# Will this change to a Trainium2 kernel pass its check?

The kernel runs 3 model parts in a row (persimmon, moonl, qwen317) on the 8 cores of one Trainium2 chip. It is written with Tile and Bass and kept as a source tree under src/, which a build step joins into one file. The check builds it, runs it in the instruction-level simulator with the race detector on, and compares the outputs with a reference. The source before the change passes.

## The change

~~~diff
--- a/src/common/exchange.py
+++ b/src/common/exchange.py
@@ -38,7 +38,7 @@
         for lo, hi, tile in chunks:
             last = ex.gather(tile[:], own[:, lo * n : hi * n])
     return chunks, last
-def to_rank0(ctx, stream, pieces, whole, behind=None, then=lambda: None):
+def to_rank0(ctx, stream, pieces, whole, behind=None, own=lambda: None, then=lambda: None):
     tc = ctx.tc
     with tc.collective(replica_groups=GROUP, shared_outs=[whole], sems=1, stream=stream) as cc:
         (got,) = cc.sems
@@ -52,22 +52,23 @@
             else:
                 total = sum(bin(get_cc_xor_peer_info(arm.logical + r, r).peer_dma_mask).count("1") for r in range(1, CORES))
                 cc.wait_entry_barrier(synchronizes=[whole])
-                for slot, mine in pieces:
-                    sent.append(ctx.nc.gpsimd.dma_start(out=slot(0), in_=mine))
+                own()
                 cc.wait_inc(got, total * len(pieces), acquire=[whole])
                 then()
             for send in sent if behind is not None else ():
                 order.after(ctx, send, behind, "others have the DMA engines")
 def publish(ctx, name, n, y, blocks, behind=None):
-    count = sum(hi - lo for lo, hi in blocks)
-    whole, at, pieces, stores = ctx.nc.dram_tensor(f"whole_{name}", [count, CORES, OWN, y.shape[-1]], BF), 0, [], []
+    count, half = sum(hi - lo for lo, hi in blocks), y.shape[-1] // 2
+    whole, at, pieces, own, stores = ctx.nc.dram_tensor(f"whole_{name}", [count, CORES, OWN, y.shape[-1]], BF), 0, [], [], []
     for lo, hi in blocks:
-        part = whole[at : at + hi - lo]
-        one = hi - lo == 1
-        pieces.append((lambda rank, part=part, one=one: part[0, rank] if one else part[:, rank], y[OWN * lo : OWN * hi, :]))
-        out, rows, half = ctx.outs[n][128 * lo : 128 * hi, :], part.rearrange("i r j f -> (i r j) f"), y.shape[-1] // 2
-        stores += [(out[:, a : a + half], rows[:, a : a + half]) for a in (0, half)]
+        part, mine = whole[at : at + hi - lo], y[OWN * lo : OWN * hi, :]
+        one, out = hi - lo == 1, ctx.outs[n][128 * lo : 128 * hi, :].rearrange("(i r j) f -> i r j f", r=CORES, j=OWN)
+        pieces.append((lambda rank, part=part, one=one: part[0, rank] if one else part[:, rank], mine))
+        own.append((out[0, 0] if one else out[:, 0], mine))
+        for cols in (slice(0, half), slice(half, 2 * half)):
+            stores.append(tuple(t[:, 1:, :, cols].rearrange("i r j f -> i (r j) f") for t in (out, part)))
         at += hi - lo
     flat = whole[:, :, :, :].rearrange("i r j f -> (i r j) f")
-    to_rank0(ctx, f"publish_{name}", pieces, flat, behind, lambda: [ctx.nc.sync.dma_start(out=out, in_=in_) for out, in_ in stores])
+    copy = lambda pairs: [ctx.nc.sync.dma_start(out=out, in_=in_) for out, in_ in pairs]
+    to_rank0(ctx, f"publish_{name}", pieces, flat, behind, lambda: copy(own), lambda: copy(stores))
 
--- a/src/common/places.py
+++ b/src/common/places.py
@@ -49,7 +49,7 @@
     "k_past": (4, A + 10, W + 106.5, W + 84, W + 110.5), "v_past": (16, W),
     "q_kT": (8, W + 16, A + 24), "q_w_qkv": (16, W + 60), "q_w_o": (8, W + 76),
     "q_x_own": (0.75, A + 9.25), "q_mine": (1 / 32, A + 9), "q_xT_own": (0.375, W + 119), "q_xT": _const(4000, 3072), "q_yT": (0.375, W + 119.5),
-    "q_sqT": (3, W + 121), "q_h": (3, W + 31), "q_part": (1, W + 35), "q_arrived": (8, W + 36), "q_y2": (1, W + 44), "q_one": (0.125, W + 45),
+    "q_sqT": (3, W + 121), "q_h": (4, W + 31), "q_part": (1, W + 35), "q_arrived": (8, W + 36), "q_y2": (1, W + 44), "q_one": (0.125, W + 45),
     "q_qk": (1, W + 45.125), "q_u": (1, W + 46.125), "q_t": (1, W + 28), "q_sq2": (1, W + 29), "q_qkv": (0.75, W + 30),
     "q_qm": (1, A + 10), "q_p": (1, A + 11), "q_pT": (1, A + 12), "q_dot": (0.5, A + 13), "q_fresh": (0.0625, A + 13.5),
     "q_mix": (0.1875, A + 13.625),
--- a/src/qwen317/heads.py
+++ b/src/qwen317/heads.py
@@ -2,11 +2,10 @@
 from src.common.arena import Banks
 from src.common.types import ACT, ALU, BF, F32
 from src.qwen317 import config as c
-from src.qwen317.take import BLOCKS
 def project(ctx, plan):
     ps = Banks(ctx, "q_qkv", [4]).next([c.ROWS, 4, c.HEAD], F32)
     for k in range(c.KT):
-        ctx.nc.tensor.matmul(ps[:], plan.h[:, k % BLOCKS, :], plan.w_qkv[:, k, :], start=k == 0, stop=k == c.KT - 1)
+        ctx.nc.tensor.matmul(ps[:], plan.h[:, k, :], plan.w_qkv[:, k, :], start=k == 0, stop=k == c.KT - 1)
     return ps
 def norm_and_turn(ctx, plan, ps):
     nc, one = ctx.nc, plan.one
--- a/src/qwen317/loads.py
+++ b/src/qwen317/loads.py
@@ -70,7 +70,4 @@
             lo, other = 64 * half, 64 - 64 * half
             nc.vector.scalar_tensor_tensor(plan.table[:, n, 1, lo : lo + 64], raw[:, 1, lo : lo + 64], factor * (2 * half - 1),
                                            raw[:, 2 + n, other : other + 64], ALU.mult, ALU.mult)
-def gain(ctx, plan):
-    for k in range(c.KT):
-        ctx.nc.vector.tensor_scalar_mul(plan.w_qkv[:, k, :], plan.w_qkv[:, k, :], ctx.const.col("qwen317_g_a", k))
 
--- a/src/qwen317/out.py
+++ b/src/qwen317/out.py
@@ -6,6 +6,9 @@
 HALF = 256
 def _quarters():
     return [(a, half, slice(16 - 16 * half, 48 - 16 * half)) for half in range(2) for a in range(4)]
+def prepare(ctx, plan):
+    plan.parts = ctx.tile("q_arrived", [P, CORES, HALF], BF)
+    ctx.nc.gpsimd.memset(plan.parts[:], 0.0)
 def begin(ctx, plan, y1):
     plan.part_ps = Banks(ctx, "q_o", [3]).next([P, HALF], F32)
     for a, half, window in _quarters():
@@ -19,18 +22,17 @@
             lo, at = 512 * a + HALF * half, window.start + 32 * d
             nc.tensor.matmul(ps[32 * a : 32 * a + 32, :], plan.mix[:, at : at + 32], plan.w_o[:, d, lo : lo + HALF],
                              start=False, stop=d == 1 and half == 1)
-    part = ctx.tile("q_part", [P, HALF], BF)
-    nc.scalar.copy(part[:], ps[:])
-    plan.parts = ctx.tile("q_arrived", [P, CORES, HALF], BF)
-    exchange.gather(ctx, "out", plan.parts[:], part[:])
+    plan.part = ctx.tile("q_part", [P, HALF], BF)
+    nc.scalar.copy(plan.part[:], ps[:])
+    exchange.to_rank0(ctx, "out", [(lambda rank: plan.parts[:, rank, :], plan.part[:])], plan.parts[:])
 def store(ctx, plan):
     nc = ctx.nc
     y = Banks(ctx, "q_y2", [0]).next([P, HALF], F32)
     for r in range(CORES):
-        nc.tensor.matmul(y[:], ctx.const.ident[:], plan.parts[:, r, :], start=r == 0, stop=r == CORES - 1)
+        nc.tensor.matmul(y[:], ctx.const.ident[:], plan.parts[:, r, :] if r else plan.part[:], start=r == 0, stop=r == CORES - 1)
     y2 = ctx.tile("q_y2", [P, HALF], BF)
     nc.vector.tensor_copy(y2[:], y[:])
-    for n, (a, half, _) in enumerate(_quarters()):
-        lo, row = 512 * a + HALF * half, 32 * a + 16 * half
-        (nc.sync, nc.scalar)[n % 2].dma_start(out=ctx.outs[2][:, lo : lo + HALF], in_=y2[row : row + 16, :])
+    out = ctx.outs[2].rearrange("b (a h c) -> a h b c", a=4, h=2)
+    for lo, queue in ((0, nc.sync), (2, nc.scalar)):
+        queue.dma_start(out=out[lo : lo + 2], in_=y2[32 * lo : 32 * lo + 64, :])
 
--- a/src/qwen317/take.py
+++ b/src/qwen317/take.py
@@ -22,19 +22,19 @@
     nc.vector.scalar_tensor_tensor(own[:], ps[:], 0.5, plan.residual[:], ALU.mult, ALU.add)
     plan.arrived = exchange.gather(ctx, "take", plan.xT[:], own[:].rearrange("p k b -> p (k b)"))
 def total(ctx, plan):
-    nc, n, half = ctx.nc, BLOCKS * c.BATCH, BLOCKS // 2
+    nc, n = ctx.nc, BLOCKS * c.BATCH
     ps = Banks(ctx, "q_x", [4]).next([P, n], F32)
     for r in range(CORES):
         nc.tensor.matmul(ps[:], ctx.const.ident[:], plan.xT[:, r, :], start=r == 0, stop=r == CORES - 1)
     y = ctx.tile("q_yT", [P, n], BF)
-    plan.h, plan.squares = (ctx.tile(name, [P, BLOCKS, c.ROWS], BF) for name in ("q_h", "q_sqT"))
+    plan.h, plan.squares = ctx.tile("q_h", [P, c.KT, c.ROWS], BF), ctx.tile("q_sqT", [P, BLOCKS, c.ROWS], BF)
     nc.vector.tensor_copy(y[:], ps[:])
-    by_block = y[:].rearrange("p (k b) -> p k b", b=c.BATCH).unsqueeze(2)
-    spread = lambda tile, lo, hi: (tile[:, lo:hi, :].rearrange("p k (r b) -> p k r b", b=c.BATCH),
-                                   by_block[:, lo:hi].broadcast_to([P, hi - lo, c.ROWS // c.BATCH, c.BATCH]))
-    for lo in (0, half):
-        nc.vector.tensor_copy(*spread(plan.h, lo, lo + half))
-    nc.scalar.activation(*spread(plan.squares, 0, BLOCKS), ACT.Square)
+    by_block, times = y[:].rearrange("p (k b) -> p k b", b=c.BATCH), c.ROWS // c.BATCH
+    for k in range(c.KT):
+        nc.vector.tensor_scalar_mul(plan.h[:, k, :].rearrange("p (r b) -> p r b", b=c.BATCH),
+                                    by_block[:, k % BLOCKS, :].unsqueeze(1).broadcast_to([P, times, c.BATCH]), ctx.const.col("qwen317_g_a", k))
+    nc.scalar.activation(plan.squares[:].rearrange("p k (r b) -> p k r b", b=c.BATCH),
+                         by_block.unsqueeze(2).broadcast_to([P, BLOCKS, times, c.BATCH]), ACT.Square)
 def norm(ctx, plan):
     nc, sums = ctx.nc, Banks(ctx, "q_ss", [5]).next([c.ROWS, 1], F32)
     one = plan.one = ctx.tile("q_one", [c.ROWS, 32], F32)
--- a/src/schedule.py
+++ b/src/schedule.py
@@ -81,6 +81,7 @@
         q_loads.turn_keys(ctx, after, quarter, keys[quarter], ring)
     ctx.stage()
     take.prepare(ctx, after, plan.x3_hi, plan.x3_lo)
+    out.prepare(ctx, after)
     ctx.stage()
     ctx.stream.hold(plan.hg_arrived)
     exchange.publish(ctx, "0", 0, plan.y0, [(0, p.TILES)], plan.hg_arrived)
@@ -94,7 +95,6 @@
     m_down.begin(ctx, before)
     with ctx.tc.manual_schedule(engines=ENGINES):
         take.part(ctx, plan, before.hid, before.w_down)
-        q_loads.gain(ctx, plan)
         m_down.tile(ctx, before, 4)
         m_down.tile(ctx, before, 0)
         take.total(ctx, plan)
~~~

## Review

The change resizes q_h in src/common/places.py; this read asks which byte ranges the tiles near q_h and q_arrived take.

~~~text
$ cat -n src/common/places.py | sed -n '1,80p'
1	SBUF_KB = 207.5
2	W, A = 16.5, 145.0
3	def _const(byte, size):
4	    return (size / 1024, byte / 1024)
5	CONST = {
6	    "ident": _const(0, 256), "mask": _const(256, 256), "ones": _const(512, 256), "pick": _const(768, 32),
7	    "first_rows": _const(8096, 4096),
8	    "vec": _const(800, 480), "eps": (32 / 1024, 1280 / 1024, 1312 / 1024), "own16": _const(1344, 32), "own": _const(1376, 192),
9	    "source": _const(9248, 96), "vec_rows": _const(1632, 256), "vec_raw": _const(1888, 256), "pick_i": _const(2848, 1152),
10	    "stats": (160 / 1024, *((2144 + 160 * i) / 1024 for i in range(4))),
11	    "rows": _const(4000, 4096),
12	    "x_own": _const(8096, 4096),
13	    "q_raw": _const(8096, 1024), "own_row": _const(9120, 64), "head": _const(9184, 32), "head_block": _const(9216, 32),
14	    "table": _const(12192, 3072), "swing": _const(15264, 1536),
15	    "m_turn_k": _const(12192, 512), "m_turn_q": _const(12704, 512), "m_cs": _const(13216, 256),
16	    "q_table": _const(13472, 2048), "of_batch": _const(15520, 1024),
17	}
18	PERSIMMON = {
19	    "w_qk_in": (4, *(W + 24 + 4 * n for n in range(4))), "w_v_in": (4, W + 40, W + 44), "w_qkv": (24, W),
20	    "w_o": (16, *(W + 24 + 16 * a for a in range(4))),
21	    "w_up": (16, *(W + 88.5 + 16 * m for m in range(2))),
22	    "w_down": (8, W, W + 8, W + 16, W + 120.5),
23	    "h": (24, A), "b_qkv": (1.5, A + 59.5), "bias": (1.5, W + 124.5), "moments": (1 / 32, 1568 / 1024, 1600 / 1024, 2784 / 1024, 2816 / 1024), "b_col": (1, A + 57),
24	    "x_half": (2, W + 88.5, W + 90.5), "x": (4, *(W + 92.5 + 4 * i for i in range(5))), "n1": (4, *(W + 112.5 + 4 * i for i in range(3))),
25	    "qT": (6, A + 24), "kT": (3, A + 30), "v": (3, A + 33), "sq": (2, A + 36), "qn": (2, A + 38, A + 40), "turned": (1, A + 42, A + 43),
26	    "tmp": (2, A + 44), "p": (1.5, A + 47, A + 48.5, A + 50), "pT": (1.5, A + 51.5, A + 53, A + 54.5),
27	    "one": (1 / 32, *(A + 56 + i / 32 for i in range(15))), "mix_out": (3, A + 56.5), "mix_in": (3, A + 59.5),
28	    "cs": (0.375, A + 46), "gain_swap": (0.125, A + 46.375), "gains": (0.25, A + 46.5), "gain_row": (0.25, A + 46.75),
29	    "shift": (1 / 32, A + 56.5 - 1 / 32), "minus_mean": (1 / 32, A + 46.75), "unit": (0.1875, A + 46.5), "shift_row": (0.75, W + 126.5),
30	    "sq2": (3, A + 51), "x1_hi": (3, A + 56.5), "x1_lo": (3, A + 32), "mean2": (0.375, A + 45), "root2": (0.375, A + 45.375),
31	    "x1": (8, A + 24), "h2": (3, A + 36), "h2_all": (9, A, A + 3, A + 9, A + 15),
32	    "hid": (12, A + 39), "relu": (1.5, A + 51, A + 52.5, A + 54), "y0": (4, A + 51),
33	    "part": (6, A + 56, A + 32), "arrived": (6, *(A + 6 * a for a in range(4))),
34	}
35	MOONL = {
36	    "m_w_q": (54, W + 24), "m_w_kv": (10.5, W + 78),
37	    "m_w_lift": (18, W + 88.5), "m_w_kT": (9, W + 106.5),
38	    "m_w_o": (12, W, W + 12, A + 39),
39	    "m_w_gu": (24, W + 24), "m_w_down": (12, W + 48),
40	    "m_n1": (3, W + 115.5), "m_h": (2, W + 118.5), "m_lat_own": (1, W + 120.5), "m_lat": (5, A), "m_latT": (5, A + 5),
41	    "m_qT": (2, A + 10), "m_rot": (1.5, A + 12), "m_t1": (3, A + 13.5), "m_t2": (3, W + 121.5), "m_rotT": (1, W + 124.5),
42	    "m_qL": (5.75, A + 32), "m_p": (1.25, A + 56, A + 57.25, A + 58.5), "m_pT": (2, A + 18, A + 20), "m_mixL": (5.75, A + 24),
43	    "m_mixT": (2, A + 30), "m_one": (1 / 32, *(A + 55 + i / 32 for i in range(16))), "m_sq": (1, A + 38),
44	    "m_x3": (6, A + 32), "m_h3": (2, A), "m_sqT": (2, A + 2), "m_x3_hi": (2, A + 4), "m_x3_lo": (2, A + 6), "m_root": (0.5, A + 8), "m_h3_all": (7.5, W + 88.5, W + 91, W + 96),
45	    "m_hid": (5, A + 44), "m_th": (1.25, A + 10, A + 11.25), "m_gate": (1.25, A + 12.5, A + 13.75),
46	    "m_part": (3, W + 103.5, W + 88.5, A + 55, A + 58, W + 91.5), "m_arrived": (3, A, A + 3, A + 6, A + 16, A + 19), "m_y1": (3, W + 116),
47	}
48	QWEN = {
49	    "k_past": (4, A + 10, W + 106.5, W + 84, W + 110.5), "v_past": (16, W),
50	    "q_kT": (8, W + 16, A + 24), "q_w_qkv": (16, W + 60), "q_w_o": (8, W + 76),
51	    "q_x_own": (0.75, A + 9.25), "q_mine": (1 / 32, A + 9), "q_xT_own": (0.375, W + 119), "q_xT": _const(4000, 3072), "q_yT": (0.375, W + 119.5),
52	    "q_sqT": (3, W + 121), "q_h": (3, W + 31), "q_part": (1, W + 35), "q_arrived": (8, W + 36), "q_y2": (1, W + 44), "q_one": (0.125, W + 45),
53	    "q_qk": (1, W + 45.125), "q_u": (1, W + 46.125), "q_t": (1, W + 28), "q_sq2": (1, W + 29), "q_qkv": (0.75, W + 30),
54	    "q_qm": (1, A + 10), "q_p": (1, A + 11), "q_pT": (1, A + 12), "q_dot": (0.5, A + 13), "q_fresh": (0.0625, A + 13.5),
55	    "q_mix": (0.1875, A + 13.625),
56	}
57	PLACES = CONST | PERSIMMON | MOONL | QWEN
~~~

The change adds out.prepare and drops q_loads.gain in src/schedule.py; this read asks what order of stages and streams comes ahead of those lines.

~~~text
$ cat -n src/schedule.py | sed -n '1,80p'
1	from concourse import mybir
2	from src.common import exchange, warm
3	from src.common.arena import Banks
4	from src.common.types import ENGINES
5	from src.moonl import attention as m_attention
6	from src.moonl import down as m_down
7	from src.moonl import latent
8	from src.moonl import loads as m_loads
9	from src.moonl import oproj as m_oproj
10	from src.moonl import query
11	from src.moonl import up as m_up
12	from src.moonl.plan import Plan as Moonl
13	from src.persimmon import attention, down, heads, ln1, ln2, loads, oproj, up
14	from src.persimmon import config as p
15	from src.persimmon.plan import Plan as Persimmon
16	from src.qwen317 import attention as q_attention
17	from src.qwen317 import heads as q_heads
18	from src.qwen317 import loads as q_loads
19	from src.qwen317 import out, take
20	from src.qwen317.plan import Plan as Qwen
21	def persimmon(ctx, plan, after):
22	    loads.x(ctx, plan, (0,), 2)
23	    loads.x(ctx, plan, (1,))
24	    loads.vectors(ctx, plan)
25	    loads.qkv(ctx, plan)
26	    loads.x(ctx, plan, (2, 3, 4, 5))
27	    heads.load_rows(ctx, plan)
28	    ctx.const.first(ctx)
29	    loads.biases(ctx, plan)
30	    loads.own_rows(ctx, plan)
31	    ctx.const.load_later(ctx)
32	    loads.o(ctx, plan)
33	    attention.run(ctx, plan, oproj.begin(ctx, plan))
34	    loads.up(ctx, plan)
35	    loads.down(ctx, plan)
36	    ctx.stage()
37	    ctx.const.later(ctx)
38	    oproj.receive(ctx, plan)
39	    ln2.run(ctx, plan)
40	    ctx.stream.hold(plan.hg_arrived)
41	    m_loads.q(ctx, after)
42	    up.run(ctx, plan)
43	    m_loads.lift(ctx, after)
44	    ctx.stage()
45	    m_loads.tables(ctx, after)
46	    q_loads.masks(ctx, later := Qwen())
47	    q_loads.tables(ctx, later)
48	    finish = down.run(ctx, plan, lambda a: moonl_begins(ctx, plan, after, a), lambda a: load_ahead(ctx, plan, after, a))
49	    ctx.stage()
50	    return finish, later
51	def load_ahead(ctx, before, plan, a):
52	    if a:
53	        ctx.stream.hold(before.sent[a])
54	        m_loads.o(ctx, plan, a - 1)
55	    if a == 1:
56	        m_loads.turn_lift(ctx, plan)
57	def moonl_begins(ctx, before, plan, a):
58	    plan.y0 = before.y
59	    if a < latent.CHUNKS:
60	        latent.squares(ctx, plan, a)
61	    if a == latent.CHUNKS - 1:
62	        latent.norm(ctx, plan)
63	def moonl(ctx, plan, after, finish_before):
64	    latent.turn_own(ctx, plan)
65	    latent.project(ctx, plan)
66	    with ctx.tc.manual_schedule(engines={mybir.EngineType.PE}):
67	        query.run(ctx, plan, lambda: latent.turn_all(ctx, plan))
68	        finish_before()
69	    ctx.stream.hold(plan.lat_arrived)
70	    keys = [q_loads.keys(ctx, quarter) for quarter in range(4)]
71	    m_loads.gate_up(ctx, plan)
72	    m_loads.down(ctx, plan)
73	    q_loads.weights(ctx, after, "q")
74	    m_attention.run(ctx, plan)
75	    m_attention.lift(ctx, plan)
76	    ctx.stage()
77	    m_oproj.run(ctx, plan)
78	    ctx.stage()
79	    ring = Banks(ctx, "kT", [2, 3])
80	    for quarter in range(4):
~~~

The table gives q_arrived W+36 to W+44 and m_w_gu W+24 to W+48, so the two places overlap. This read asks where out.prepare falls relative to the readers of m_w_gu.

~~~text
$ cat -n src/schedule.py | sed -n '76,150p'
76	    ctx.stage()
77	    m_oproj.run(ctx, plan)
78	    ctx.stage()
79	    ring = Banks(ctx, "kT", [2, 3])
80	    for quarter in range(4):
81	        q_loads.turn_keys(ctx, after, quarter, keys[quarter], ring)
82	    ctx.stage()
83	    take.prepare(ctx, after, plan.x3_hi, plan.x3_lo)
84	    ctx.stage()
85	    ctx.stream.hold(plan.hg_arrived)
86	    exchange.publish(ctx, "0", 0, plan.y0, [(0, p.TILES)], plan.hg_arrived)
87	    q_loads.weights(ctx, after, "kv")
88	    q_loads.values(ctx, after)
89	    q_loads.output(ctx, after)
90	    m_up.run(ctx, plan)
91	    ctx.stage()
92	def moonl_ends_and_qwen(ctx, before, plan):
93	    ctx.const.log_and_exp(ctx)
94	    m_down.begin(ctx, before)
95	    with ctx.tc.manual_schedule(engines=ENGINES):
96	        take.part(ctx, plan, before.hid, before.w_down)
97	        q_loads.gain(ctx, plan)
98	        m_down.tile(ctx, before, 4)
99	        m_down.tile(ctx, before, 0)
100	        take.total(ctx, plan)
101	        ps = q_heads.project(ctx, plan)
102	        take.norm(ctx, plan)
103	        q_heads.norm_and_turn(ctx, plan, ps)
104	        m_down.send(ctx, before, "m_down", (4, 0), ctx.trigger)
105	        m_down.tile(ctx, before, 1)
106	        m_down.send(ctx, before, "m_down_2", (1,))
107	        q_attention.queries(ctx, plan)
108	        last = m_down.collect(ctx, before, (4,))
109	        s = q_attention.scores(ctx, plan)
110	        q_attention.softmax(ctx, plan, s)
111	        last()
112	        m_down.tile(ctx, before, 2, ("act",))
113	        m_down.tile(ctx, before, 3, ("act",))
114	        m_down.send(ctx, before, "m_down_3", (2, 3))
115	        m_down.collect(ctx, before, (0, 1))()
116	        exchange.publish(ctx, "1_a", 1, before.y, [(0, 2), (4, 5)])
117	        out.begin(ctx, plan, before.y)
118	        q_attention.mix(ctx, plan)
119	        out.send(ctx, plan)
120	        m_down.collect(ctx, before, (2, 3))()
121	        exchange.publish(ctx, "1_b", 1, before.y, [(2, 4)])
122	        warm.pe(ctx, 8, before.w_down[:, 0, :512], 2)
123	        out.store(ctx, plan)
124	def run(ctx):
125	    first, second = Persimmon(), Moonl()
126	    finish, third = persimmon(ctx, first, second)
127	    moonl(ctx, second, third, finish)
128	    moonl_ends_and_qwen(ctx, second, third)
~~~

The first read gave q_h three KB at W+31; the change makes it four, ending where q_part begins at W+35. This listing asks where the places table is consumed and where a tile's slot is made.

~~~text
$ grep -rnE 'PLACES|def tile|def stage|def hold|release|\.free\(' src
src/main.py:8:def tile_stack_persimmon_moonl_qwen317_kernel(tc, ins, outs):
src/moonl/down.py:11:def tile(ctx, plan, i, engines=("act", "dve")):
src/common/ctx.py:10:    def tile(self, name, shape, dtype):
src/common/ctx.py:12:    def stage(self):
src/common/arena.py:2:from src.common.places import PLACES, SBUF_KB
src/common/arena.py:14:    def tile(self, name, shape, dtype):
src/common/arena.py:15:        size, *slots = PLACES[name]
src/common/stream.py:9:    def hold(self, wait):
src/common/places.py:57:PLACES = CONST | PERSIMMON | MOONL | QWEN
~~~

out.prepare would stand after take.prepare and before m_up.run, while m_w_gu at W+24 to W+48 may still be read. This read asks what the arena does when a new tile overlaps a live one.

~~~text
$ cat -n src/common/arena.py | sed -n '1,70p'
1	from contextlib import ExitStack
2	from src.common.places import PLACES, SBUF_KB
3	KB = 1024
4	BANK = 2 * KB
5	SIZE = {"bfloat16": 2, "float32": 4}
6	class Arena:
7	    def __init__(self, tc):
8	        self.stack, self.count, self.turns = ExitStack(), 0, {}
9	        self.sb = self.stack.enter_context(tc.sbuf_pool(name="arena", bufs=1))
10	        self.ps = self.stack.enter_context(tc.psum_pool(name="banks", bufs=1))
11	    def _tag(self, name):
12	        self.count += 1
13	        return f"{name}_{self.count}"
14	    def tile(self, name, shape, dtype):
15	        size, *slots = PLACES[name]
16	        turn = self.turns[name] = self.turns.get(name, -1) + 1
17	        offset, need = int(slots[turn % len(slots)] * KB), SIZE[dtype.name]
18	        for n in shape[1:]:
19	            need *= n
20	        assert need <= size * KB and offset + need <= SBUF_KB * KB and offset % 32 == 0, (name, need, size, offset)
21	        return self.sb.tile(shape, dtype, name=name, tag=self._tag(name), offset=offset)
22	    def bank(self, name, shape, dtype, bank):
23	        return self.ps.tile(shape, dtype, name=name, tag=self._tag(name), offset=bank * BANK)
24	    def close(self):
25	        self.stack.close()
26	class Banks:
27	    def __init__(self, ctx, name, banks):
28	        self.mem, self.name, self.banks, self.turn = ctx.mem, name, list(banks), 0
29	    def next(self, shape, dtype):
30	        bank = self.banks[self.turn % len(self.banks)]
31	        self.turn += 1
32	        return self.mem.bank(self.name, shape, dtype, bank)
~~~

The schedule places m_up.run after both prepare steps. This read asks how tile and stage work in the context.

~~~text
$ cat -n src/common/ctx.py | sed -n '1,50p'
1	from src.common.arena import Arena
2	from src.common.consts import Consts
3	from src.common.stream import Stream
4	class Ctx:
5	    def __init__(self, tc, ins, outs):
6	        self.tc, self.nc = tc, tc.nc
7	        self.ins, self.outs = {k: v[:] for k, v in ins.items()}, [v[:] for v in outs]
8	        self.mem, self.stream, self.flip = Arena(tc), Stream(self), 0
9	        self.const = Consts(self)
10	    def tile(self, name, shape, dtype):
11	        return self.mem.tile(name, shape, dtype)
12	    def stage(self):
13	        self.tc.no_sync_barrier()
14	    def turn(self):
15	        self.flip ^= 1
16	        return self.flip
~~~

The places table gives the name m_w_gu to W+24 to W+48. This listing asks who allocates it and who reads it, over the whole source.

~~~text
$ grep -rnE 'm_w_gu|m_w_down|q_arrived|q_h"|w_gu|g_a|m_w_q"|m_w_lift|turn_lift|to_rank0' src
src/qwen317/loads.py:75:        ctx.nc.vector.tensor_scalar_mul(plan.w_qkv[:, k, :], plan.w_qkv[:, k, :], ctx.const.col("qwen317_g_a", k))
src/qwen317/take.py:30:    plan.h, plan.squares = (ctx.tile(name, [P, BLOCKS, c.ROWS], BF) for name in ("q_h", "q_sqT"))
src/qwen317/out.py:24:    plan.parts = ctx.tile("q_arrived", [P, CORES, HALF], BF)
src/moonl/latent.py:22:    turn.with_gain(ctx, Banks(ctx, "m_turn", [6, 7]), plan.n1, lambda k: plan.h[:, k, :], "moonl_g_a")
src/moonl/up.py:25:                        last = nc.tensor.matmul(y[:], plan.w_gu[:, part, k, 128 * m : 128 * m + 128], h4[:, 4 * half : 4 * half + 4, k - lo, :],
src/moonl/up.py:30:        s.finish([plan.w_gu, *(h for _, _, h in plan.hg)], "full")
src/moonl/loads.py:9:    plan.w_q = ctx.tile("m_w_q", [P, c.KT, c.HEADS, c.HEAD_Q], BF)
src/moonl/loads.py:13:    plan.w_lift = ctx.tile("m_w_lift", [P, c.LT, c.HEADS, 256], BF)
src/moonl/loads.py:20:    plan.w_gu = ctx.tile("m_w_gu", [P, 2, c.KT, c.MY_HIDDEN], BF)
src/moonl/loads.py:21:    ctx.stream.load(plan.w_gu, *((plan.w_gu[:, n], ctx.ins[f"moonl_w_{name}"].rearrange("(k p) c -> p k c", p=P))
src/moonl/loads.py:24:    plan.w_down = ctx.tile("m_w_down", [P, c.HT, c.WIDTH], BF)
src/moonl/loads.py:41:def turn_lift(ctx, plan):
src/moonl/oproj.py:47:        plan.hg, plan.hg_arrived = gather_chunks(ctx, "m_norm", "m_h3_all", own[:].rearrange("p k t -> p (k t)"), n, CHUNKS)
src/schedule.py:40:    ctx.stream.hold(plan.hg_arrived)
src/schedule.py:56:        m_loads.turn_lift(ctx, plan)
src/schedule.py:85:    ctx.stream.hold(plan.hg_arrived)
src/schedule.py:86:    exchange.publish(ctx, "0", 0, plan.y0, [(0, p.TILES)], plan.hg_arrived)
src/schedule.py:93:    ctx.const.log_and_exp(ctx)
src/common/consts.py:4:ROWS = [("persimmon_g_a", 16), ("persimmon_b_a", 16)]
src/common/consts.py:5:LATER = [("moonl_g_a", 12)]
src/common/consts.py:6:BLOCKS = [("persimmon_g_m", 16), ("persimmon_b_m", 16), ("persimmon_b_up", 8), ("moonl_g_c", 3), ("moonl_g_m", 12), ("qwen317_g_a", 16)]
src/common/consts.py:26:    def log_and_exp(self, ctx):
src/common/consts.py:30:        self.log_and_exp(ctx)
src/common/places.py:36:    "m_w_q": (54, W + 24), "m_w_kv": (10.5, W + 78),
src/common/places.py:37:    "m_w_lift": (18, W + 88.5), "m_w_kT": (9, W + 106.5),
src/common/places.py:39:    "m_w_gu": (24, W + 24), "m_w_down": (12, W + 48),
src/common/places.py:52:    "q_sqT": (3, W + 121), "q_h": (3, W + 31), "q_part": (1, W + 35), "q_arrived": (8, W + 36), "q_y2": (1, W + 44), "q_one": (0.125, W + 45),
src/common/exchange.py:41:def to_rank0(ctx, stream, pieces, whole, behind=None, then=lambda: None):
src/common/exchange.py:72:    to_rank0(ctx, f"publish_{name}", pieces, flat, behind, lambda: [ctx.nc.sync.dma_start(out=out, in_=in_) for out, in_ in stores])
src/persimmon/ln2.py:49:        plan.hg, plan.hg_arrived = gather_chunks(ctx, "ln2", "h2_all", own[:].rearrange("p k t -> p (k t)"), n, CHUNKS)
src/persimmon/loads.py:13:    for n, name in enumerate(("g_a", "b_a")):
src/persimmon/qkv.py:11:        evac.copy(ctx, plan.w_qkv[:, lo:hi, k, :], raw(plan, part, k), ctx.const.col("persimmon_g_a", k), on=on)
~~~

The listing shows that up.py line 25 reads plan.w_gu and line 30 hands it to s.finish, both later in the program than the new memset. The sizes of m_w_gu depend on constants KT and MY_HIDDEN. This listing asks for the values in the config file of moonl.

~~~text
$ grep -rnE '^[A-Z_, ]+ =' src/moonl/config.py
2:TOKENS, WIDTH, HEADS, NOPE, ROT, LAT, HIDDEN = 640, 1536, 12, 128, 64, 384, 4096
3:HEAD_Q = NOPE + ROT
4:EPS = 1e-6
5:SCALE = 0.093819419
6:TILES = TOKENS // 128
7:KT = WIDTH // 128
8:LT = LAT // 128
9:PAIRS = HEADS // 2
10:MY_TOKENS = TILES * OWN
11:ROWS = PAIRS * OWN
12:MY_HIDDEN = HIDDEN // CORES
13:HT = MY_HIDDEN // 128
14:EIGHT = ("core_a", "core_b", "hbm")
15:SHARDS = {"moonl_w_gate": (None, EIGHT), "moonl_w_up": (None, EIGHT), "moonl_w_down": (EIGHT, None)}
~~~

The arena passes an offset to the pool with a fresh tag and bufs of one, with no check of overlap in arena.py. This listing asks where the documentation speaks of overlapping tiles, their release and deadlock.

~~~text
$ grep -rnE 'offset.*overlap|overlap.*(tile|slot|release)|deadlock|Deadlock' docs
(library or docs, not printed)
~~~

The values are KT 12 and MY_HIDDEN 512 (4096 over 8 cores), so m_w_gu fills W+24 to W+48. The listing pointed to 02-tile.md lines 48, 62 and 206; this read asks the rule for a tile still read after an overlapping one is written.

~~~text
$ cat -n docs/trainium-docs/programming-models/02-tile.md | sed -n '44,80p'
(library or docs, not printed)
~~~

Page lines 48 to 66 showed that, for SBUF or PSUM tiles placed by offset, the first write is held until each tile written before on the same bytes has been used for the last time, here by m_up's matmuls behind the stage at line 84. This listing asks what the barrier of ctx.stage does.

~~~text
$ grep -rnE no_sync_barrier lib/concourse
(library or docs, not printed)
~~~

The listing pointed to tile_rust.pyi lines 823 and 824. This read asks whether instructions written after the barrier can be scheduled before those written ahead of it.

~~~text
$ cat -n lib/concourse/tile_rust.pyi | sed -n '800,826p'
(library or docs, not printed)
~~~

The stub showed that, outside a tile_critical body, the barrier orders each engine's later instructions behind those traced earlier in its basic block, and adds no waits. If a strict barrier comes later, loops, branches and block() bodies behind that one lose this order, unless no_sync_barrier is called again. The memset and its stage, against m_up's reads of m_w_gu, now decide the case.

## Verdict

1. The change allocates q_arrived and clears it on gpsimd in out.prepare, directly behind take.prepare (schedule.py 83) and before ctx.stage() at line 84. Before, q_arrived was allocated in out.send, after m_up.run.
2. Bytes: q_arrived starts at W+36 KB and takes 8 * 256 * 2 = 4096 bytes, to W+40. m_w_gu starts at W+24 and takes 2 * 12 * 512 * 2 = 24576 bytes, to W+48. They overlap.
3. m_w_gu is written earlier (schedule.py 71, loads.py 20-21). Its reads are the matmuls at up.py 25, inside m_up.run (schedule.py 90); up.py 30 hands it to s.finish.
4. Under Tile's offset rule, the memset waits for the last use of m_w_gu, which is in m_up.
5. ctx.stage is no_sync_barrier (ctx.py 13), with the order that the stub gives it, and it stands between the memset and m_up.run. The memset needs m_up, and m_up must follow the barrier that follows the memset. This cycle weighs most and should fire in the build.
6. q_h: 4 KB from W+31 ends at W+35, where q_part starts, and q_part ends at W+36. No overlap there; earlier tenants were not traced further.
7. Left open: to_rank0's entry barrier against the memset on other cores, its count, the rank-0 stores in publish, the rearranged output and the gain's rounding. The count and the gain's rounding matter only if the build succeeds.

Forecast: deadlock.

## The check

~~~text
tile_stack_persimmon_moonl_qwen317.py: 46 modules, 1798 lines
E   concourse.bass_interp.DeadlockException: Deadlock detected!
E   Tile q_arrived_3928 (needed by I-3929, InstMemset from src/qwen317/out.py:11) is waiting for a slot of tag 'q_arrived_520' of pool 'arena' (bufs=1); live tiles on the bytes of that tag's free slots: m_w_gu_3264.
E   If tiles on the same bytes must be live at the same time, give one of them other bytes, for example with offset= or a larger ring window.
Core 0 deadlocked waiting for tile slot q_arrived_3928 (space=SB, bytes=524288, tag=Some("q_arrived_520_arena_95")) in I-3929
(cores stuck: [0]; every core's waits and its program are in check.log)
1 failed
~~~

## Finding the cause

The build did stop on that cycle: m_w_gu holds the bytes the memset of q_arrived needs. The table gives A+39 to A+51 to m_w_o's third slot; this read asks whether oproj.py holds its last readers, before the memset.

~~~text
$ cat -n src/moonl/oproj.py | sed -n '1,60p'
1	from src.common import norms
2	from src.common.arena import Banks
3	from src.common.exchange import gather_chunks
4	from src.common.types import ACT, ALU, BF, ENGINES, F32, P
5	from src.moonl import config as c
6	CHUNKS = (2, 4, 6)
7	STEP = 3
8	def blocks(ctx, plan, b):
9	    nc, n, y = ctx.nc, c.MY_TOKENS, ctx.mem.bank("m_x3T", [P, STEP, c.MY_TOKENS], F32, 4 + b)
10	    for a in range(STEP):
11	        m = STEP * b + a
12	        cols = slice(128 * (m % 4), 128 * (m % 4) + 128)
13	        nc.tensor.matmul(y[:, a, :], plan.y0[:n, 128 * m : 128 * m + 128], ctx.const.ident[:n, :n], start=True, stop=False)
14	        for k in range(c.KT):
15	            nc.tensor.matmul(y[:, a, :], plan.w_o[m // 4][:, k, cols], plan.mixT[:, k, :], start=False, stop=k == c.KT - 1)
16	    return y
17	def run(ctx, plan):
18	    nc, n, count = ctx.nc, c.MY_TOKENS, c.KT // STEP
19	    own, sq = ctx.tile("m_h3", [P, c.KT, n], BF), ctx.tile("m_sqT", [P, c.KT, n], BF)
20	    plan.x3_hi, plan.x3_lo = ctx.tile("m_x3_hi", [P, c.KT, n], BF), ctx.tile("m_x3_lo", [P, c.KT, n], BF)
21	    total, root = ctx.mem.bank("m_ss", [P, n], F32, 1), ctx.tile("m_root", [P, n], F32)
22	    gain = lambda m: ctx.const.col("moonl_g_m", m)
23	    def add_squares(b):
24	        for m in range(STEP * b, STEP * b + STEP):
25	            nc.tensor.matmul(total[:], ctx.const.ones[:], sq[:, m, :], start=m == 0, stop=m == c.KT - 1)
26	    def halve(b, y):
27	        part = slice(STEP * b, STEP * b + STEP)
28	        nc.vector.tensor_copy(plan.x3_hi[:, part, :], y[:])
29	        nc.vector.tensor_tensor(plan.x3_lo[:, part, :], y[:], plan.x3_hi[:, part, :], ALU.subtract)
30	    with ctx.tc.manual_schedule(engines=ENGINES):
31	        for b in range(count):
32	            y = blocks(ctx, plan, b)
33	            nc.scalar.activation(sq[:, STEP * b : STEP * b + STEP, :], y[:], ACT.Square)
34	            if b:
35	                add_squares(b - 1)
36	            if b < count - 1:
37	                for a in range(STEP):
38	                    nc.scalar.mul(own[:, STEP * b + a, :], y[:, a, :], gain(STEP * b + a))
39	                halve(b, y)
40	        add_squares(count - 1)
41	        norms.inverse_root(ctx, root[:], total[:], c.EPS, 1.0 / c.WIDTH)
42	        for lo, hi in ((0, 2), (2, 6), (6, c.KT - STEP)):
43	            nc.vector.tensor_tensor(own[:, lo:hi, :], own[:, lo:hi, :], root[:].unsqueeze(1).broadcast_to([P, hi - lo, n]), ALU.mult)
44	        for a in range(STEP):
45	            nc.vector.scalar_tensor_tensor(own[:, c.KT - STEP + a, :], y[:, a, :], gain(c.KT - STEP + a), root[:], ALU.mult, ALU.mult)
46	        halve(count - 1, y)
47	        plan.hg, plan.hg_arrived = gather_chunks(ctx, "m_norm", "m_h3_all", own[:].rearrange("p k t -> p (k t)"), n, CHUNKS)
48	        plan.x3, ring = ctx.tile("m_x3", [n, c.WIDTH], F32), Banks(ctx, "m_x3", [0, 1])
49	        for a in range(c.WIDTH // 512):
50	            rows = ring.next([n, 512], F32)
51	            for m in range(4):
52	                for k, half in enumerate((plan.x3_hi, plan.x3_lo)):
53	                    nc.tensor.matmul(rows[:, 128 * m : 128 * m + 128], half[:, 4 * a + m, :], ctx.const.ident[:], start=k == 0, stop=k == 1)
54	            nc.scalar.copy(plan.x3[:, 512 * a : 512 * a + 512], rows[:])
~~~

The table shows few tiles between A+39 and A+43. This listing asks, over the whole source, for each place whose slots begin from A+32 to A+43, and for each reader of plan.w_o.

~~~text
$ grep -rnE 'A \+ (3[2-9]|4[0-3])|\.w_o\b|"m_x3"|"m_sq"' src
src/qwen317/loads.py:14:    plan.w_o = ctx.tile("q_w_o", [P, c.HEADS_A_KEY, c.WIDTH], BF)
src/qwen317/loads.py:15:    ctx.stream.rows(plan.w_o, ctx.ins["qwen317_w_o"], order="(k p) c -> p k c")
src/qwen317/out.py:23:            nc.tensor.matmul(ps[32 * a : 32 * a + 32, :], plan.mix[:, at : at + 32], plan.w_o[:, d, lo : lo + HALF],
src/moonl/latent.py:10:    sq = ctx.tile("m_sq", [n, 512], BF)
src/moonl/latent.py:28:    sq = ctx.tile("m_sq", [n, 512], BF)
src/moonl/plan.py:3:        self.w_o = []
src/moonl/loads.py:18:    plan.w_o.append(tile)
src/moonl/oproj.py:15:            nc.tensor.matmul(y[:, a, :], plan.w_o[m // 4][:, k, cols], plan.mixT[:, k, :], start=False, stop=k == c.KT - 1)
src/moonl/oproj.py:48:        plan.x3, ring = ctx.tile("m_x3", [n, c.WIDTH], F32), Banks(ctx, "m_x3", [0, 1])
src/common/places.py:25:    "qT": (6, A + 24), "kT": (3, A + 30), "v": (3, A + 33), "sq": (2, A + 36), "qn": (2, A + 38, A + 40), "turned": (1, A + 42, A + 43),
src/common/places.py:30:    "sq2": (3, A + 51), "x1_hi": (3, A + 56.5), "x1_lo": (3, A + 32), "mean2": (0.375, A + 45), "root2": (0.375, A + 45.375),
src/common/places.py:31:    "x1": (8, A + 24), "h2": (3, A + 36), "h2_all": (9, A, A + 3, A + 9, A + 15),
src/common/places.py:32:    "hid": (12, A + 39), "relu": (1.5, A + 51, A + 52.5, A + 54), "y0": (4, A + 51),
src/common/places.py:33:    "part": (6, A + 56, A + 32), "arrived": (6, *(A + 6 * a for a in range(4))),
src/common/places.py:38:    "m_w_o": (12, W, W + 12, A + 39),
src/common/places.py:42:    "m_qL": (5.75, A + 32), "m_p": (1.25, A + 56, A + 57.25, A + 58.5), "m_pT": (2, A + 18, A + 20), "m_mixL": (5.75, A + 24),
src/common/places.py:43:    "m_mixT": (2, A + 30), "m_one": (1 / 32, *(A + 55 + i / 32 for i in range(16))), "m_sq": (1, A + 38),
src/common/places.py:44:    "m_x3": (6, A + 32), "m_h3": (2, A), "m_sqT": (2, A + 2), "m_x3_hi": (2, A + 4), "m_x3_lo": (2, A + 6), "m_root": (0.5, A + 8), "m_h3_all": (7.5, W + 88.5, W + 91, W + 96),
src/persimmon/attention.py:95:                    warm.pe(ctx, 1, plan.w_o[0][:, 0, :], 1)
src/persimmon/attention.py:103:        warm.pe(ctx, 2, plan.w_o[0][:, 0, :])
src/persimmon/loads.py:44:    plan.w_o = columns(ctx, "persimmon_w_o", "w_o", [P, c.KT, 512], 4, "(k p) c -> p k c")
src/persimmon/oproj.py:42:            ctx.nc.tensor.matmul(plan.x1_ps[b][:, a, :], plan.w_o[b][:, k, 128 * a : 128 * a + 128], mix, start=False, stop=last)
~~~

oproj.py line 15 holds m_w_o's reads, in m_oproj.run at schedule.py 77, two stages before the memset; the listed moonl and qwen317 places between A+39 and A+43 are m_w_o's third slot alone. This run asks whether q_arrived can be cleared early on those bytes.

The message names q_arrived, needed by the memset at out.py 11, and the live tile m_w_gu. The diff's new line in schedule.py, out.prepare(ctx, after), puts this memset before a no_sync_barrier and before m_up.run. q_arrived begins at W+36 and takes 8 * 256 * 2 = 4096 bytes, inside m_w_gu's range W+24 to W+48. The memset waits until m_w_gu has had its last use; the matmuls at up.py 25 are that use, and the barrier keeps them behind the memset. Neither can be scheduled. The patch gives q_arrived the 4 KB from A+39 to A+43. They belong to m_w_o's third slot, whose reads at oproj.py 15 are traced before the memset, so the early clear stays where the change wanted it.

~~~diff
--- a/src/common/places.py
+++ b/src/common/places.py
@@ -49,7 +49,7 @@
     "k_past": (4, A + 10, W + 106.5, W + 84, W + 110.5), "v_past": (16, W),
     "q_kT": (8, W + 16, A + 24), "q_w_qkv": (16, W + 60), "q_w_o": (8, W + 76),
     "q_x_own": (0.75, A + 9.25), "q_mine": (1 / 32, A + 9), "q_xT_own": (0.375, W + 119), "q_xT": _const(4000, 3072), "q_yT": (0.375, W + 119.5),
-    "q_sqT": (3, W + 121), "q_h": (4, W + 31), "q_part": (1, W + 35), "q_arrived": (8, W + 36), "q_y2": (1, W + 44), "q_one": (0.125, W + 45),
+    "q_sqT": (3, W + 121), "q_h": (4, W + 31), "q_part": (1, W + 35), "q_arrived": (4, A + 39), "q_y2": (1, W + 44), "q_one": (0.125, W + 45),
     "q_qk": (1, W + 45.125), "q_u": (1, W + 46.125), "q_t": (1, W + 28), "q_sq2": (1, W + 29), "q_qkv": (0.75, W + 30),
     "q_qm": (1, A + 10), "q_p": (1, A + 11), "q_pT": (1, A + 12), "q_dot": (0.5, A + 13), "q_fresh": (0.0625, A + 13.5),
     "q_mix": (0.1875, A + 13.625),
~~~

The build should get past the tile slot of q_arrived, since m_w_o is finished before the memset. The kernel likely passes; the collective to rank 0 under its entry barrier and the stores of the outputs are among the parts not yet traced.

~~~text
tile_stack_persimmon_moonl_qwen317.py: 46 modules, 1798 lines
Relative error of output 0 in the simulator: 4.107e-03
Relative error of output 1 in the simulator: 5.474e-03
Relative error of output 2 in the simulator: 5.837e-03
1 passed
~~~

## Why

The out.prepare call added to src/schedule.py traces a memset of q_arrived before ctx.stage(), a no_sync_barrier, and before m_up.run. In src/common/places.py q_arrived began at W+36, inside m_w_gu's W+24 to W+48. The memset waited for m_w_gu's last use, the matmuls at src/moonl/up.py line 25, which the barrier ordered behind it. The build stopped with a deadlock naming the memset at out.py line 11 and the live tile m_w_gu. With only q_arrived's entry changed, to 4 KB at A+39, the check passed. That isolates the bytes; no run isolates the barrier. In these runs, the first write of q_arrived failed on bytes of a tile whose reads were traced behind the next stage, and held on bytes of a tile whose reads were traced before that write.

Read before the verdict: src/common/places.py:1-80, src/schedule.py:1-80, src/schedule.py:76-150, src/common/arena.py:1-70, src/common/ctx.py:1-50, docs/trainium-docs/programming-models/02-tile.md:44-80, lib/concourse/tile_rust.pyi:800-826.
